# Will this change to a Trainium2 kernel pass its check?

The kernel runs 3 model parts in a row (stable3, qwenmoe, mobilellm) on the 8 cores of one Trainium2 chip. It is written with Tile and Bass and kept as a source tree under src/, which a build step joins into one file. The check builds it, runs it in the instruction-level simulator with the race detector on, and compares the outputs with a reference. The source before the change passes.

## The change

~~~diff
--- a/src/qwenmoe/config.py
+++ b/src/qwenmoe/config.py
@@ -20,10 +20,9 @@
 def loads_in(ins):
     out = []
     for e in range(EXPERTS):
-        for name in ("gate", "up"):
-            w = matrix(ins, name, e).rearrange("(c p j) n -> p c (j n)", p=128, j=J)
-            for h in range(HALVES):
-                src = w[:, STEP * h:STEP * h + STEP]
+        for h in range(HALVES):
+            for name in ("gate", "up"):
+                src = matrix(ins, name, e).rearrange("(c p j) n -> p c (j n)", p=128, j=J)[:, STEP * h:STEP * h + STEP]
                 out.append(Load(f"qw_{name}{e}{h}", [128, STEP, J * F], lambda t, src=src: [(t[:], src)]))
     return out
 def loads_down(ins, part):
--- a/src/qwenmoe/experts.py
+++ b/src/qwenmoe/experts.py
@@ -1,18 +1,18 @@
 from src.common.flip import flip
 from src.common.gated import scaled_times, silu
 from src.common.products import along
-from src.qwenmoe.config import CHUNKS, EXPERTS, F, GATE, HALVES, HID, J, SCALES, STEP, UP
-def matmuls(kit, e, name, ready=()):
+from src.qwenmoe.config import CHUNKS, EXPERTS, F, GATE, HID, J, SCALES, STEP, UP
+def matmuls(kit, e, h, ready=()):
     mem, stream = kit.mem, kit.stream
-    out = mem.bank[(GATE if name == "gate" else UP)[e % 2]][:96, 0:F]
-    for h in range(HALVES):
-        load = f"qw_{name}{e}{h}"
-        w = stream.wait(kit.nc.tensor, load)
-        for c in range(STEP * h, STEP * h + STEP):
-            if ready and c % 2 == 0:
-                ready[c // 2][0].wait(kit.nc.tensor, ready[c // 2][1])
-            for j in range(J):
-                [mm] = along(kit, [out], mem["ht2"][:, J * c + j, :], [w[:, c % STEP, F * j:F * j + F]], c == j == 0, c == CHUNKS - 1 and j == J - 1)
+    outs = [mem.bank[banks[e % 2]][:96, 0:F] for banks in (GATE, UP)]
+    loads = [f"qw_{name}{e}{h}" for name in ("gate", "up")]
+    ws = [stream.wait(kit.nc.tensor, load) for load in loads]
+    for c in range(STEP * h, STEP * h + STEP):
+        if ready and c % 2 == 0:
+            ready[c // 2][0].wait(kit.nc.tensor, ready[c // 2][1])
+        for j in range(J):
+            mms = along(kit, outs, mem["ht2"][:, J * c + j, :], [w[:, c % STEP, F * j:F * j + F] for w in ws], c == j == 0, c == CHUNKS - 1 and j == J - 1)
+    for mm, load in zip(mms, loads):
         stream.free(mm, load)
 def factor(kit, e):
     return kit.mem["stat"][:96, SCALES + e:SCALES + e + 1]
--- a/src/qwenmoe/layer.py
+++ b/src/qwenmoe/layer.py
@@ -20,27 +20,25 @@
             free = [(dve, hid[e - 2])] if e > 1 else []
             for line, count in free:
                 line.wait(nc.tensor, count)
-            experts.matmuls(kit, e, "gate", () if e else ready)
+            experts.matmuls(kit, e, 0, () if e else ready)
             if e:
                 hid.append(experts.turn(kit, e - 1, shown[e - 1]))
             if e == 1:
                 down.seed_a(kit, 1)
             if e > 1:
                 down.matmuls_a(kit, 0, e - 2, hid[e - 2])
-            experts.matmuls(kit, e, "up")
+            experts.matmuls(kit, e, 1, () if e else ready)
             shown.append(experts.rows(kit, e, scaled, free))
         last = EXPERTS - 1
-        down.matmuls_a(kit, 1, 0)
+        down.matmuls_a(kit, 0, last - 1, hid[last - 1])
         hid.append(experts.turn(kit, last, shown[last]))
-        down.matmuls_a(kit, 1, 1, hid[1])
-        down.matmuls_a(kit, 0, last - 1, hid[last - 1])
         stored = halves.store(kit, DOWN_A[0], down.matmuls_a(kit, 0, last, hid[last]), mem["part_a0"])
         ends(sec, stored, *(mem[t] for t in (*ROWS, "ht2", "silu2", "rows2", "hid2", "gates_in", "part_a0", "place", "y0", "tab16", "gain2",
                                              "sq2", "stat", "x_all", "minus_half")), *mem.bank)
 def second_half(kit):
     mem = kit.mem
     with section(kit, "qw_second") as sec:
-        for e in range(2, EXPERTS):
+        for e in range(EXPERTS):
             done = down.matmuls_a(kit, 1, e)
         ends(sec, halves.store(kit, DOWN_A[1], done, mem["part_a1"]), mem["hid2"], mem["part_a1"], *(mem.bank[b] for b in DOWN_A[1]))
 
--- a/src/stable3/config.py
+++ b/src/stable3/config.py
@@ -13,8 +13,8 @@
     out = []
     for c in range(CHUNKS):
         for name in ("gate", "up"):
-            w = ins[f"stable3_w_{name}"].rearrange("(c p j) n -> c p (j n)", p=128, j=J)[c]
-            out.append(Load(f"st_{name}{c}", [128, J * F], lambda t, w=w: [(t[:], w)]))
+            w = ins[f"stable3_w_{name}"].rearrange("(c j p) n -> c p j n", p=128, j=J)[c]
+            out.append(Load(f"st_{name}{c}", [128, J, F], lambda t, w=w: [(t[:], w)]))
     wd = ins["stable3_w_down"]
     for d, tiles in enumerate(DOWN_LOADS):
         rows, first = HID[tiles[0]], 128 * tiles[0]
--- a/src/stable3/gate_up.py
+++ b/src/stable3/gate_up.py
@@ -1,6 +1,6 @@
 from src.common.gated import silu, times
 from src.common.products import Spot, across
-from src.stable3.config import CHUNKS, F, GATE, HID, J, TILES, UP
+from src.stable3.config import CHUNKS, GATE, HID, J, TILES, UP
 def spots(mem, banks):
     return [Spot(mem.bank[banks[m // 4]], HID[m], 96 * (m % 4)) for m in range(7)]
 def matmuls(kit, ht_ready):
@@ -16,7 +16,7 @@
             def chunk(js, ms):
                 mm = None
                 for j in js:
-                    cols = [w[:, F * j + 128 * m:F * j + 128 * m + HID[m]] for m in ms]
+                    cols = [w[:, j, 128 * m:128 * m + HID[m]] for m in ms]
                     mm = across(kit, [places[m] for m in ms], cols, mem["ht1"][:, J * c + j, :], c == j == 0, J * c + j == TILES - 1)
                 return mm
             if c < CHUNKS - 1:
--- a/src/stable3/norm.py
+++ b/src/stable3/norm.py
@@ -11,7 +11,7 @@
     act.inc(nc.scalar.copy(out=mem["tab16"][:, 0:MAIN_W], in_=mem["tab32"][:, 0:MAIN_W]))
     made = act.inc(nc.scalar.mul(kit.c16["eighth"], kit.c32["ident"][:, 0:96], 0.125))
     act.wait(nc.tensor, made)
-    op, ps = flip(kit, VEC, [mem["vec_in"][:, j:512:J] for j in range(J)], 10)
+    op, ps = flip(kit, VEC, [mem["vec_in"][:, 128 * j:128 * j + 128] for j in range(J)], 10)
     pe.wait(nc.scalar, pe.inc(op))
     for v in range(2):
         src = ps[:, 0:40].rearrange("p (j v c) -> p v c j", j=J, v=2)[:, v]
@@ -44,7 +44,7 @@
         dve.wait(nc.tensor, zs[c])
         if c == 4:
             ready[0][0].wait(nc.tensor, ready[0][1])
-        op, ps = flip(kit, FLIP[c % 4], [z[:, 512 * c + j:512 * c + 512:J] for j in range(J)], 96)
+        op, ps = flip(kit, FLIP[c % 4], [z[:, 512 * c + 128 * j:512 * c + 128 * j + 128] for j in range(J)], 96)
         flipped = pe.inc(op)
         eng, line = ((nc.vector, dve), (nc.scalar, act))[c % 2]
         pe.wait(eng, flipped)
~~~

## Review

The change reorders the weight loads, the gate and up products and the second down half of qwenmoe, and the row layout of stable3. Which files make up src/?

~~~text
$ wc -l src/*
    1 src/NAME
  206 src/build.py
   65 src/common/arena.py
   30 src/common/consts.py
   17 src/common/evacuate.py
   87 src/common/exchange.py
    9 src/common/flip.py
   13 src/common/gated.py
   17 src/common/halves.py
   12 src/common/kit.py
   30 src/common/lines.py
   19 src/common/outputs.py
   15 src/common/products.py
    7 src/common/rms.py
   26 src/common/shards.py
   82 src/common/stream.py
   65 src/common/vectors.py
    3 src/common/warm.py
    6 src/main.py
   42 src/mobilellm/attend.py
   45 src/mobilellm/config.py
   17 src/mobilellm/finish.py
   30 src/mobilellm/keys.py
   61 src/mobilellm/mlp.py
   35 src/mobilellm/out.py
   57 src/mobilellm/project.py
   58 src/mobilellm/queries.py
   47 src/mobilellm/softmax.py
   36 src/qwenmoe/config.py
   42 src/qwenmoe/down.py
   32 src/qwenmoe/experts.py
   57 src/qwenmoe/fill.py
   13 src/qwenmoe/head.py
   45 src/qwenmoe/layer.py
   13 src/qwenmoe/scale.py
   22 src/qwenmoe/tokens.py
   84 src/schedule.py
   23 src/stable3/config.py
   21 src/stable3/down.py
   41 src/stable3/gate_up.py
   38 src/stable3/layer.py
   62 src/stable3/norm.py
   14 src/stable3/rest.py
 1645 total
~~~

The listing shows 43 files with the qwenmoe and stable3 folders and common helpers. How does qwenmoe/layer.py order the expert loop, the a-half of down and the release of tiles before the change?

~~~text
$ cat -n src/qwenmoe/layer.py | sed -n '1,45p'
1	from src.common import halves
2	from src.common.evacuate import ends
3	from src.common.lines import section
4	from src.common.warm import warm
5	from src.qwenmoe import down, experts, scale, tokens
6	from src.qwenmoe.config import DOWN_A, DOWN_B, EXPERTS, ROWS, UP
7	def run(kit, upto):
8	    nc, mem, lines, dve = kit.nc, kit.mem, kit.lines, kit.lines["dve"]
9	    with section(kit, "qwenmoe") as sec:
10	        for name in ("sparse", "kt"):
11	            sec.ends(lines["pool"], lines["pool"].inc(nc.gpsimd.memset(mem[name][:], 0.0)), mem[name])
12	        kit.stream.issue(upto)
13	        down.seed_a(kit, 0)
14	        warm(kit, DOWN_B[1], 22)
15	        warm(kit, UP[0], 2)
16	        ready = tokens.features(kit)
17	        scaled = scale.factors(kit)
18	        shown, hid = [], []
19	        for e in range(EXPERTS):
20	            free = [(dve, hid[e - 2])] if e > 1 else []
21	            for line, count in free:
22	                line.wait(nc.tensor, count)
23	            experts.matmuls(kit, e, "gate", () if e else ready)
24	            if e:
25	                hid.append(experts.turn(kit, e - 1, shown[e - 1]))
26	            if e == 1:
27	                down.seed_a(kit, 1)
28	            if e > 1:
29	                down.matmuls_a(kit, 0, e - 2, hid[e - 2])
30	            experts.matmuls(kit, e, "up")
31	            shown.append(experts.rows(kit, e, scaled, free))
32	        last = EXPERTS - 1
33	        down.matmuls_a(kit, 1, 0)
34	        hid.append(experts.turn(kit, last, shown[last]))
35	        down.matmuls_a(kit, 1, 1, hid[1])
36	        down.matmuls_a(kit, 0, last - 1, hid[last - 1])
37	        stored = halves.store(kit, DOWN_A[0], down.matmuls_a(kit, 0, last, hid[last]), mem["part_a0"])
38	        ends(sec, stored, *(mem[t] for t in (*ROWS, "ht2", "silu2", "rows2", "hid2", "gates_in", "part_a0", "place", "y0", "tab16", "gain2",
39	                                             "sq2", "stat", "x_all", "minus_half")), *mem.bank)
40	def second_half(kit):
41	    mem = kit.mem
42	    with section(kit, "qw_second") as sec:
43	        for e in range(2, EXPERTS):
44	            done = down.matmuls_a(kit, 1, e)
45	        ends(sec, halves.store(kit, DOWN_A[1], done, mem["part_a1"]), mem["hid2"], mem["part_a1"], *(mem.bank[b] for b in DOWN_A[1]))
~~~

The listing shows src/qwenmoe/down.py with 42 lines. What does matmuls_a wait for, which banks does it write, and what does seed_a do with parts 0 and 1?

~~~text
$ cat -n src/qwenmoe/down.py | sed -n '1,42p'
1	from src.common.halves import beside, blocks, spot
2	from src.common.products import along
3	from src.qwenmoe.config import B, DOWN_A, DOWN_B, EXPERTS, HID
4	def pieces(first, width):
5	    out, a = [], first
6	    while a < first + width:
7	        end = min(first + width, (a // 512 + 1) * 512)
8	        out.append((a - first, a // 512, a % 512, end - a))
9	        a = end
10	    return out
11	def seed_a(kit, half):
12	    mem, banks = kit.mem, DOWN_A[half]
13	    for b, g, first in blocks():
14	        for at, n, src, width in pieces(first, 288):
15	            beside(kit, spot(kit, banks, b, g, at, width), g, mem["place"][:, n, 48 * half:48 * half + 48], mem["y0"][:, src:src + width], at == 0, False)
16	def matmuls_a(kit, half, e, hid_ready=None):
17	    nc, mem, pe, stream = kit.nc, kit.mem, kit.lines["pe"], kit.stream
18	    done, load = [], f"qw_down_a{e}"
19	    w = stream.wait(nc.tensor, load)
20	    if hid_ready:
21	        kit.lines["dve"].wait(nc.tensor, hid_ready)
22	    def some(m, which, stop=False):
23	        mm = None
24	        for b, g, first in which:
25	            mm = beside(kit, spot(kit, DOWN_A[half], b, g), g, mem["hid2"][:HID[m], 3 * e + m, 48 * half:48 * half + 48],
26	                        w[:HID[m], m, first:first + 288], False, stop)
27	        return mm
28	    if e < EXPERTS - 1:
29	        mm = [some(m, blocks()) for m in range(3)][-1]
30	    else:
31	        for b in range(2):
32	            mm = [some(m, blocks()[2 * b:2 * b + 2], m == 2) for m in range(3)][-1]
33	            done += [(kit.lines["freed"], stream.count_of(load))] if half and b else [(pe, pe.inc(mm))]
34	    if half:
35	        stream.free(mm, load)
36	    return done
37	def seed(kit):
38	    mm = None
39	    for bank, (first, width) in zip(DOWN_B, B):
40	        for at, n, src, wide in pieces(first, width):
41	            [mm] = along(kit, [kit.mem.bank[bank][:96, at:at + wide]], kit.mem["place"][:, n, :], [kit.mem["y0"][:, src:src + wide]], at == 0, False)
42	    return mm
~~~

The listing shows src/qwenmoe/config.py with 36 lines. Which banks, halves, steps and loads does it set?

~~~text
$ cat -n src/qwenmoe/config.py | sed -n '1,36p'
1	from src.common.stream import Load, columns
2	D, F = 2048, 352
3	EXPERTS = 4
4	J = 2
5	TILES = 16
6	CHUNKS = TILES // J
7	HID = [128, 128, 96]
8	FOLD = (0, 1)
9	TURNS = (2, 3, 6, 7)
10	GATE, UP = (0, 2), (1, 3)
11	SCALES = 53
12	HALVES = 2
13	STEP = CHUNKS // HALVES
14	A = 1152
15	B = [(1152, 448), (1600, 448)]
16	DOWN_A, DOWN_B = ((4, 5), (6, 7)), (5, 6)
17	ROWS = ("y0_0", "y0_1", "y0_2", "y0_3")
18	def matrix(ins, name, e):
19	    return ins[f"qwenmoe_w_{name}"][e] if e < 3 else ins[f"qwenmoe_w_s{name[0]}"]
20	def loads_in(ins):
21	    out = []
22	    for e in range(EXPERTS):
23	        for name in ("gate", "up"):
24	            w = matrix(ins, name, e).rearrange("(c p j) n -> p c (j n)", p=128, j=J)
25	            for h in range(HALVES):
26	                src = w[:, STEP * h:STEP * h + STEP]
27	                out.append(Load(f"qw_{name}{e}{h}", [128, STEP, J * F], lambda t, src=src: [(t[:], src)]))
28	    return out
29	def loads_down(ins, part):
30	    first, end, count = {"a": (0, A, 1), "b": (A, D, 1)}[part]
31	    out = []
32	    for e in range(EXPERTS):
33	        w = matrix(ins, "down", e)[:, first:end]
34	        main, tail = w[0:256].rearrange("(k p) n -> p k n", p=128), w[256:352]
35	        out.append(Load(f"qw_down_{part}{e}", [128, 3, end - first], lambda t, main=main, tail=tail: columns(t[:, 0:2, :], main, count) + [(t[:96, 2, :], tail)]))
36	    return out
~~~

The listing shows src/common/stream.py with 82 lines. How are load slots assigned, waited for and freed, and does the order of frees matter?

~~~text
$ cat -n src/common/stream.py | sed -n '1,80p'
1	from dataclasses import dataclass, field
2	from src.common.arena import RING, size_of
3	from src.common.kit import BF16
4	from src.common.lines import Line
5	SEMS = 8
6	def columns(dst, src, count):
7	    n = dst.shape[2] // count
8	    return [(dst[:, :, n * i:n * i + n], src[:, :, n * i:n * i + n]) for i in range(count)]
9	@dataclass
10	class Load:
11	    name: str
12	    shape: list
13	    pieces: object
14	    tensor: object = None
15	    ready: int = 0
16	    line: object = None
17	    after: int = 0
18	    dmas: list = field(default_factory=list)
19	class Stream:
20	    def __init__(self, kit, loads, frees):
21	        self.kit, self.loads, self.issued, self.frees, self.released = kit, loads, 0, frees, 0
22	        assert sorted(frees) == sorted(ld.name for ld in loads)
23	        self.by_name = {ld.name: ld for ld in loads}
24	        self.lines = [Line(kit.tc, f"load{i}") for i in range(SEMS)]
25	        for line in self.lines:
26	            kit.lines[line.name] = line
27	        self.freed = kit.lines["freed"] = Line(kit.tc, "freed")
28	        self.plan()
29	    def plan(self):
30	        at, spans, counts = 0, [], [0] * SEMS
31	        for i, ld in enumerate(self.loads):
32	            n = size_of(ld.shape, BF16)
33	            if at + n > RING:
34	                at = 0
35	            ld.tensor = self.kit.mem.put(f"w{i}", ld.shape, BF16, self.kit.mem.ring_at + at)
36	            ld.after = max([0] + [self.count_of(self.loads[k].name) for k, (a, b) in enumerate(spans) if a < at + n and at < b])
37	            spans.append((at, at + n))
38	            at += n
39	            ld.line, ld.dmas = self.lines[i % SEMS], ld.pieces(ld.tensor)
40	            counts[i % SEMS] += 16 * len(ld.dmas)
41	            ld.ready = counts[i % SEMS]
42	        for i in range(1, len(self.loads)):
43	            self.loads[i].after = max(self.loads[i].after, self.loads[i - 1].after)
44	    def issue(self, upto, hold=None):
45	        sync = self.kit.nc.sync
46	        for line, count in hold or ():
47	            line.wait(sync, count)
48	        last = self.loads.index(self.by_name[upto])
49	        while self.issued <= last:
50	            ld = self.loads[self.issued]
51	            if ld.after:
52	                self.freed.wait(sync, ld.after)
53	            if self.issued >= SEMS:
54	                ld.line.wait(sync, self.loads[self.issued - SEMS].ready)
55	            for dst, src in ld.dmas:
56	                count = ld.line.inc(sync.dma_start(out=dst, in_=src), 16)
57	            assert count == ld.ready
58	            self.issued += 1
59	    def wait(self, engine, name):
60	        ld = self.by_name[name]
61	        if ld.ready > ld.line.entry:
62	            ld.line.wait(engine, ld.ready)
63	        self.read.add(name)
64	        return ld.tensor
65	    def free(self, inst, name):
66	        assert self.frees[self.released] == name, (name, self.frees[self.released])
67	        self.released += 1
68	        self.freed.inc(inst)
69	    def count_of(self, name):
70	        return self.frees.index(name) + 1
71	    def begin(self):
72	        self.first, self.read = (self.released, self.issued), set()
73	    def ends(self, sec):
74	        for i in range(self.first[0], self.released):
75	            sec.ends(self.freed, i + 1, self.by_name[self.frees[i]].tensor)
76	        for ld in self.loads[self.first[1]:self.issued]:
77	            if ld.name not in self.frees[:self.released]:
78	                sec.ends(ld.line, ld.ready, ld.tensor)
79	        for name in sorted(self.read - {*self.frees[:self.released]}):
80	            for line in (self.kit.lines["pe"], self.freed):
~~~

The listing shows src/schedule.py with 84 lines. In which order are loads queued, and where are the sections placed?

~~~text
$ cat -n src/schedule.py | sed -n '1,80p'
1	from concourse.engine_type import EngineType
2	from src.common import consts, outputs, vectors
3	from src.common.arena import Arena
4	from src.common.exchange import Exchange, mine_pieces, row_pieces
5	from src.common.kit import Kit
6	from src.common.lines import Line, section
7	from src.common.stream import Stream
8	from src.mobilellm import attend, finish, keys, mlp, out, project
9	from src.mobilellm import config as mobilellm_config
10	from src.mobilellm.config import MINE
11	from src.qwenmoe import config as qwenmoe_config
12	from src.qwenmoe import head
13	from src.qwenmoe import layer as qwenmoe
14	from src.qwenmoe.fill import Fill
15	from src.stable3 import config as stable3_config
16	from src.stable3 import layer as stable3
17	from src.stable3 import rest as stable3_rest
18	def loads(ins):
19	    into, a, b = qwenmoe_config.loads_in(ins), qwenmoe_config.loads_down(ins, "a"), qwenmoe_config.loads_down(ins, "b")
20	    return (stable3_config.loads(ins) + into[:8] + a[:1] + into[8:12] + a[1:2] + into[12:] + a[2:]
21	            + mobilellm_config.loads_project(ins) + mobilellm_config.loads_past(ins, "k") + b[:1] + mobilellm_config.loads_past(ins, "v")
22	            + mobilellm_config.loads_out(ins) + b[1:] + stable3_rest.loads(ins) + mobilellm_config.loads_mlp(ins))
23	def frees(names):
24	    first = [n for n in names if n.startswith("st_") and n != "st_rest" or n.startswith(("qw_gate", "qw_up"))]
25	    return first + ["qw_down_a0", "qw_down_a1", "qw_down_a2", "qw_down_a3", "mo_qkv", "mo_k", "qw_down_b0", "mo_v", "qw_down_b1", "mo_o",
26	                    "qw_down_b2", "qw_down_b3", "st_rest", "mo_gate", "mo_up", "mo_down"]
27	def run(tc, ins, outs):
28	    kit = Kit(tc, ins, outs)
29	    mem = kit.mem = Arena(kit.nc)
30	    kit.lines = {name: Line(tc, name) for name in ("xin", "tab", "vin", "small", "place", "pe", "act", "dve", "pool")}
31	    with mem.stack, tc.manual_schedule(engines={EngineType.Pool, EngineType.SP}), Exchange(kit) as x:
32	        stream = loads(ins)
33	        kit.stream = Stream(kit, stream, frees([ld.name for ld in stream]))
34	        consts.embed(kit)
35	        first_layer(kit, mem, x)
36	        second_layer(kit, mem, x)
37	        third_layer(kit, mem, x)
38	def first_layer(kit, mem, x):
39	    stable3.run(kit, "qw_up31")
40	    x.at("y0 parts").rows_to_owners((mem["got1"][:], mem["part1"][:]))
41	def second_layer(kit, mem, x):
42	    vectors.spread(kit)
43	    head.run(kit)
44	    x.at("y0").owned_to_all([mem[name] for name in qwenmoe_config.ROWS], mem["y0"], 512)
45	    qwenmoe.run(kit, "mo_v")
46	    x.at("y1 parts").halves_to_owners(mem["gotf"], mem["part_a0"], hold=True)
47	def third_layer(kit, mem, x):
48	    nc, outs = kit.nc, kit.outs
49	    kit.fill = Fill(kit)
50	    qwenmoe.second_half(kit)
51	    filled(kit, "y1", 1)
52	    project.run(kit, "mo_down")
53	    x.at("qkv parts").sequences_to_owners(mem["gq"], mem["pq"])
54	    x.at("second parts").halves_to_owners(mem["gots"], mem["part_a1"])
55	    keys.run(kit)
56	    attend.run(kit)
57	    x.at("mix").slots_to_all(mem["mt_all"], mem["mt"])
58	    filled(kit, "mix", 11)
59	    outputs.mine(kit, "y1r", ("gotf", "gots"), 1)
60	    out.run(kit)
61	    x.at("h4").mine_to_all(mem["h4a"], mem["h4b"], mem["pay"])
62	    x.at("h4 sums").row_to_all(mem["ss_all"], mem["ss_row"])
63	    x.at("early rows").to_rank0([p for h in range(2) for p in mine_pieces(mem["out1"][48 * h:48 * h + 48], mem["y1r"][:, h, :], MINE)])
64	    filled(kit, "h4", 13, ("b", "o"))
65	    x.at("rest parts").rows_to_owners((mem["got2"][:], mem["part_b"][:]), (mem["got_o"][:], mem["part_o"][:]))
66	    mlp.run(kit)
67	    x.at("mlp parts").halves_to_owners(mem["got4"], mem["part4"])
68	    nc.sync.dma_start(out=outs[1][:, 0:1152], in_=mem["out1"][:])
69	    for n, name in enumerate(qwenmoe_config.ROWS):
70	        nc.sync.dma_start(out=outs[0][:, 512 * n:512 * n + 512], in_=mem[name][:])
71	    outputs.rows(kit, "y1b", "got2", 0, 2, 448, 6, "dve")
72	    outputs.rows(kit, "y0r", "got_o", 0, 1, 512, 7, "act")
73	    x.at("rest rows").to_rank0(row_pieces(mem["out1b"], mem["y1b"], 2, 448) + row_pieces(mem["out0b"], mem["y0r"], 1, 512))
74	    finish.run(kit)
75	    x.at("y2 rows").to_rank0(mine_pieces(mem["out2"], mem["y2"], MINE))
76	    nc.sync.dma_start(out=outs[1][:, 1152:], in_=mem["out1b"][:])
77	    nc.sync.dma_start(out=outs[0][:, 2048:], in_=mem["out0b"][:])
78	    nc.sync.dma_start(out=outs[2][:, :], in_=mem["out2"][:])
79	def filled(kit, name, steps, stores=()):
80	    with section(kit, f"fill_{name}") as sec:
~~~

Stream.issue lines 51 and 52 hold SP on freed counts, lines 53 and 54 on the count of an earlier load, and the change moves frees of qw_down_a0 and a1 into qw_second. Hazards: SP blocked on those frees, a lost hid2 wait, pairwise frees, stale stable3 layout. Stream.plan places loads in a ring of RING bytes from the arena. What is RING?

~~~text
$ cat -n src/common/arena.py | sed -n '1,65p'
1	from contextlib import ExitStack
2	from src.common.consts import WIDTH
3	from src.common.kit import BF16, F32
4	FIXED = {
5	    "tab32": ([128, WIDTH], F32), "tab16": ([128, WIDTH], BF16), "place": ([128, 4, 96], BF16), "minus_half": ([128, 12], F32),
6	    "gain2": ([128, 16], F32), "ga": ([128, 2], F32), "gm": ([128, 2], F32), "turn": ([128, 128], BF16),
7	    "stat": ([128, 64], F32),
8	    "x_all": ([96, 2560], BF16), "hid1": ([128, 7, 96], BF16), "y0": ([128, 512], BF16), "hid2": ([128, 12, 96], BF16),
9	    "y0_0": ([96, 512], BF16), "y0_1": ([96, 512], BF16), "y0_2": ([96, 512], BF16), "y0_3": ([96, 512], BF16), "part_o": ([96, 512], BF16),
10	    "got2": ([96, 896], BF16), "gots": ([96, 4, 144], BF16), "y1r": ([48, 2, 144], BF16), "got_o": ([96, 512], BF16), "y1b": ([64, 448], BF16), "y0r": ([32, 512], BF16),
11	    "qkv_tail": ([16, 1920], BF16), "xt": ([128, 2, 48], BF16), "xg": ([128, 2, 48], BF16), "sq3": ([128, 2, 48], F32),
12	    "p": ([128, 193], F32), "pb": ([128, 193], BF16), "pt": ([96, 2, 128], BF16), "dg": ([128, 120], BF16), "pn": ([6, 120], BF16),
13	    "mt": ([128, 9, 6], BF16), "x2": ([128, 2, 48], F32), "sq4": ([128, 2, 48], F32),
14	    "pay": ([128, 2, 48], BF16), "ss_row": ([1, 48], F32), "rdiag": ([48, 48], F32), "r4": ([128, 48], F32), "gate4": ([128, 144], F32), "up4": ([128, 144], F32),
15	    "silu4": ([128, 144], F32), "hid4": ([128, 3, 48], BF16), "y2": ([48, 144], BF16),
16	    "gotf": ([96, 4, 144], BF16), "gq": ([48, 1922], BF16), "mt_all": ([128, 8, 54], BF16), "ss_all": ([8, 48], F32), "h4a": ([128, 8, 48], BF16),
17	    "h4b": ([128, 48], BF16), "got4": ([96, 4, 144], BF16),
18	    "out0b": ([96, 512], BF16), "out1": ([96, 1152], BF16), "out1b": ([96, 896], BF16), "out2": ([48, 1152], BF16),
19	}
20	ZONES = {
21	    "low": {
22	        "z1": (0, [96, 2560], BF16), "ht1": (5120, [128, 20, 96], BF16), "silu1": (8960, [128, 672], F32), "part1": (11648, [96, 2048], BF16),
23	        "kt": (0, [128, 18, 194], BF16), "sparse": (7008, [128, 18 * 38], BF16), "pq": (11840, [112, 962], BF16),
24	    },
25	    "high": {
26	        "turn_parts": (1408, [128, 2, 128], F32), "place32": (4480, [128, 4, 96], F32),
27	        "silu2": (0, [96, 2, 352], F32), "rows2": (2816, [96, 2, 352], BF16),
28	    },
29	    "rows": {
30	        "vec_in": (0, [10, 512], BF16), "rows": (1024, [8, 864], BF16), "gates_in": (2752, [96, 3], BF16), "vec1f": (2784, [128, 2, 20], F32),
31	        "qk": (0, [128, 384], BF16), "v_new": (768, [32, 384], BF16), "qt": (1536, [128, 3, 4, 6], BF16),
32	    },
33	    "parts": {
34	        "got1": (0, [96, 2048], BF16), "sq2": (0, [96, 2048], BF16),
35	        "part_a0": (0, [112, 576], BF16), "part_a1": (1152, [112, 576], BF16), "part_b": (2304, [96, 896], BF16),
36	    },
37	    "tokens": {"ht2": (0, [128, 16, 96], BF16), "part4": (768, [112, 576], BF16)},
38	}
39	RING = 118 * 1024
40	def size_of(shape, dtype):
41	    n = 4 if dtype == F32 else 2
42	    for d in shape[1:]:
43	        n *= d
44	    return -(-n // 32) * 32
45	class Arena:
46	    def __init__(self, nc):
47	        self.nc, self.stack, self.t = nc, ExitStack(), {}
48	        self.start = -(-nc.sbuf_base // 32) * 32
49	        at = 0
50	        for name, (shape, dtype) in FIXED.items():
51	            self.put(name, shape, dtype, at)
52	            at += size_of(shape, dtype)
53	        for uses in ZONES.values():
54	            for name, (offset, shape, dtype) in uses.items():
55	                self.put(name, shape, dtype, at + offset)
56	            at += max(offset + size_of(shape, dtype) for offset, shape, dtype in uses.values())
57	        self.ring_at = at
58	        self.total = at + RING
59	        self.fence = self.stack.enter_context(nc.sbuf_tensor("arena", [128, self.total // 2], BF16))
60	        self.bank = [self.stack.enter_context(nc.psum_tensor(f"bank{i}", [128, 512], F32)) for i in range(8)]
61	    def put(self, name, shape, dtype, at):
62	        self.t[name] = self.nc.alloc_sbuf_tensor_at(name, shape, dtype, offset=self.start + at)
63	        return self.t[name]
64	    def __getitem__(self, name):
65	        return self.t[name]
~~~

schedule.py queues loads of mobilellm after the a loads, with mo_v last in qwenmoe.run. What shapes do mo_qkv, mo_k and mo_v have?

~~~text
$ cat -n src/mobilellm/config.py | sed -n '1,45p'
1	from src.common.stream import Load, columns
2	D, MINE = 1152, 144
3	SEQ, GROUPS, HEADS, E = 6, 6, 3, 64
4	PAIRS = SEQ * GROUPS // 2
5	BAND = 5
6	PITCH = 38
7	KEYS = 193
8	NEW = 96
9	TILES = 9
10	def row_of(i):
11	    return 32 * (i // BAND) + 6 * (i % BAND)
12	HID = 3
13	ROWS_MINE = [(0, 128), (128, 16)]
14	PROJECT = (0, 1, 2)
15	UPPER = 64
16	SUMS = 960
17	LOWER = 962
18	PQ_AT = (0, LOWER, 384, LOWER + 384, 768, LOWER + 768)
19	XT, SQ = 3, 3
20	KEY_FLIP = (0, 1)
21	QK, V, SS, FLIP, ROT, SCORES, MIX, PN = (0, 3), 1, 2, 4, 7, 0, 2, 1
22	def both(ap):
23	    return ap[:, 0:128].rearrange("p (i t) -> p i t", i=2)[:, :, 0:48]
24	def loads_project(ins):
25	    return [Load("mo_qkv", [128, 1920], lambda t: pieces_project(ins, t, 0))]
26	def pieces_project(ins, t, i):
27	    (first, rows), out, at = ROWS_MINE[i], [], 0
28	    for name, width in (("q", D), ("k", 384), ("v", 384)):
29	        out.append((t[:rows, at:at + width], ins[f"mobilellm_w_{name}"][first:first + rows, :]))
30	        at += width
31	    return out
32	def loads_past(ins, name):
33	    src = ins[f"mobilellm_{name}_past"].rearrange("b g (p h) e -> p (b g) (h e)", h=2)
34	    return [Load(f"mo_{name}", [96, 36, 128], lambda t: [(t[:, i:i + 9], src[:, i:i + 9]) for i in range(0, 36, 9)])]
35	def loads_out(ins):
36	    src = ins["mobilellm_w_o"].rearrange("(k p) n -> p k n", p=128)
37	    return [Load("mo_o", [128, TILES, MINE], lambda t: [(t[:], src)])]
38	def loads_mlp(ins):
39	    out = []
40	    for name in ("gate", "up"):
41	        w = ins[f"mobilellm_w_{name}"].rearrange("(r f) n -> r f n", f=MINE)
42	        main, rest = w[:, 0:128].rearrange("r p n -> p r n"), w[:, 128:MINE]
43	        out.append(Load(f"mo_{name}", [128, TILES, 384], lambda t, main=main, rest=rest: [(t[:, 0:8, :], main), (t[:, 8, :], rest)]))
44	    wd = ins["mobilellm_w_down"].rearrange("(k p) n -> p k n", p=128)
45	    return out + [Load("mo_down", [128, HID, D], lambda t: columns(t[:], wd, 3))]
~~~

schedule.py queues stable3 loads first. What shapes and how many loads does stable3/config.py give, so that the ring offsets can be worked out?

~~~text
$ cat -n src/stable3/config.py | sed -n '1,23p'
1	from src.common.stream import Load
2	D, F = 2560, 864
3	CHUNKS, J = 5, 4
4	TILES = CHUNKS * J
5	HID = [128] * 6 + [96]
6	GATE, UP = (0, 1), (2, 3)
7	FLIP = (4, 5, 6, 7)
8	VEC = 0
9	DOWN = (4, 5, 6, 7)
10	MAIN = 2048
11	DOWN_LOADS = [(0, 1), (2, 3), (4,), (5,), (6,)]
12	def loads(ins):
13	    out = []
14	    for c in range(CHUNKS):
15	        for name in ("gate", "up"):
16	            w = ins[f"stable3_w_{name}"].rearrange("(c p j) n -> c p (j n)", p=128, j=J)[c]
17	            out.append(Load(f"st_{name}{c}", [128, J * F], lambda t, w=w: [(t[:], w)]))
18	    wd = ins["stable3_w_down"]
19	    for d, tiles in enumerate(DOWN_LOADS):
20	        rows, first = HID[tiles[0]], 128 * tiles[0]
21	        src = wd[first:first + rows * len(tiles), 0:MAIN].rearrange("(k p) n -> p k n", p=rows)
22	        out.append(Load(f"st_down{d}", [rows, len(tiles), MAIN], lambda t, src=src: [(t[:], src)]))
23	    return out
~~~

Ring sums from printed sizes: mo_v lands at 0 to 9216, over the fifth and sixth qwenmoe loads, count 21, below 32 for qw_down_a0, so SP stays free in qwenmoe. The changed matmuls hands two outputs to along and takes one instruction per output for the frees. Does along return one matmul per output, in order, with start and stop for each?

~~~text
$ cat -n src/common/products.py | sed -n '1,15p'
1	def across(kit, spots, weights, tokens, first, last):
2	    mm = None
3	    for spot, w in zip(spots, weights):
4	        mm = kit.nc.tensor.matmul(spot.ap, lhsT=w, rhs=tokens, start=first and spot.opens, stop=last, skip_group_check=True)
5	    return mm
6	class Spot:
7	    def __init__(self, bank, rows, at, width=96):
8	        self.ap, self.opens = bank[:rows, at:at + width], at == 0
9	def along(kit, outs, hidden, rows, start, stop):
10	    return [kit.nc.tensor.matmul(out, lhsT=hidden, rhs=row, start=start, stop=stop, skip_group_check=True) for out, row in zip(outs, rows)]
11	def fold(kit, bank, sel, parts, width, opens=True):
12	    mm = None
13	    for n, part in enumerate(parts):
14	        mm = kit.nc.tensor.matmul(bank[32 * n:32 * n + 32, 0:width], lhsT=sel, rhs=part, start=opens, stop=True, tile_position=(0, 32 * n))
15	    return mm
~~~

along returns one matmul per output in order. The value risk in stable3 rests on the order that the flips, vec_in and weights use. How does stable3/layer.py load vec_in?

~~~text
$ cat -n src/stable3/layer.py | sed -n '1,38p'
1	from src.common import vectors
2	from src.common.consts import MAIN_W
3	from src.common.lines import section
4	from src.stable3 import down, gate_up, norm
5	def run(kit, upto):
6	    nc, mem, lines = kit.nc, kit.mem, kit.lines
7	    with section(kit, "stable3") as sec:
8	        kit.x_ready = lines["xin"].inc(nc.sync.dma_start(out=mem["x_all"][:], in_=kit.ins["stable3_x"][:, :]), 16)
9	        lines["tab"].inc(nc.sync.dma_start(out=mem["tab32"][:, 0:MAIN_W], in_=kit.tables[0][:, :]), 16)
10	        for i, name in enumerate(("stable3_g_m", "stable3_b_m")):
11	            src = kit.ins[name].rearrange("(c f) -> c f", c=5)
12	            lines["vin"].inc(nc.scalar.dma_start(out=mem["vec_in"][5 * i:5 * i + 5, :], in_=src), 16)
13	        pool = lines["pool"]
14	        pool.wait(nc.gpsimd, pool.inc(nc.gpsimd.memset(mem["minus_half"][:], -0.5)))
15	        kit.stream.issue("st_down4")
16	        vectors.load(kit)
17	        std = norm.stats(kit)
18	        vectors.made(kit)
19	        for name in ("out0b", "out1", "out1b", "out2"):
20	            sec.ends(pool, pool.inc(nc.gpsimd.memset(mem[name][:], 0.0)), mem[name])
21	        vec = norm.gains(kit)
22	        ready = norm.features(kit, std, vec)
23	        up_done = gate_up.matmuls(kit, ready)
24	        down.seed(kit)
25	        hid = gate_up.hidden(kit, up_done)
26	        done = down.matmuls(kit, hid)
27	        down.store(kit, done)
28	        kit.stream.issue(upto)
29	        for line in (lines["act"], lines["dve"]):
30	            for name in ("x_all", "stat", "z1", "ht1", "silu1", "hid1", "part1", "tab16", "tab32", "vec_in", "vec1f", "minus_half"):
31	                sec.ends(line, line.total, mem[name])
32	            for b in range(8):
33	                sec.ends(line, line.total, mem.bank[b])
34	        for name in ("rows", "gates_in", "qkv_tail"):
35	            sec.ends(lines["small"], lines["small"].total, mem[name])
36	        for name in ("tab16", "tab32", "place32", "ga", "gm"):
37	            sec.ends(pool, pool.total, mem[name])
38	        sec.ends(lines["place"], lines["place"].total, mem["place32"])
~~~

stable3/layer.py line 11 splits vec_in as c f without permuting. The norm flips call flip with four column slices. Does flip place slice j at columns rows*j, and does it demand a stride, so that contiguous slices keep the same output layout?

~~~text
$ cat -n src/common/flip.py | sed -n '1,9p'
1	from src.common.kit import BF16
2	def flip(kit, bank, views, width, pitch=None):
3	    ps = kit.mem.bank[bank][:].bitcast(BF16)
4	    op = None
5	    for i, view in enumerate(views):
6	        at = (pitch or width) * i
7	        rows, cols = view.shape[0], view.shape[1]
8	        op = kit.nc.tensor.transpose(ps[:cols, at:at + width], view, kit.c16["ident"][:rows, 0:width])
9	    return op, ps
~~~

With no pitch, as in the norm flips, flip keeps slice j at columns width times j. How section entry orders qw_second stays open, as does hold in the y1 exchange. Does the changed kernel pass on these lines?

## Verdict

1. The change pairs gate and up per half, moves the half-1 down products of matmuls_a into qw_second, and gives stable3 contiguous rows.
2. SP: the heaviest risk is a load issued in qwenmoe needing qw_down_a0's free, now in qw_second. With RING 120832, a0 lies at 22528 to 29440. mo_v wraps to 0 to 9216, over the fifth and sixth qwenmoe loads: count 15 + 6 = 21, against 32 for a0. No cycle.
3. Pairs: loads_in, the frees list and matmuls agree on gate, up per half. products.py line 10 returns one matmul per output.
4. The hid[e - 2] wait precedes both products.
5. qw_second: how section entry orders it and what hold does were not read, so this stays open with small weight.
6. Values: flips, vec_in and weights all use 512c + 128j + p; qwenmoe keeps its own layout. Likely passes.

Forecast: passes.

## The check

~~~text
tile_stack_stable3_qwenmoe_mobilellm.py: 41 modules, 1478 lines
Relative error of output 0 in the simulator: 3.066e-03
Relative error of output 1 in the simulator: 4.717e-03
Relative error of output 2 in the simulator: 6.170e-03
1 passed
~~~

## What the pass rests on

The changed kernel passes, with errors 3.066e-03, 4.717e-03 and 6.170e-03. The safety seems to rest most on the load limit mo_v in schedule.py line 45, since frees of qw_down_a0 now come in qw_second. Where do the docs speak of a section's done counts?

~~~text
$ grep -rnE 'tile_critical|done=' docs
(library or docs, not printed)
~~~

Which lines of lib/concourse/tile.py describe done counts?

~~~text
$ grep -rnE 'critical|done=|alloc_semaphore' lib/concourse/tile.py
(library or docs, not printed)
~~~

No line of tile.py in that list describes done; the docs list pointed to docs/trainium-docs/programming-models/02-tile.md lines 118 to 160. What do these lines say of a section's done counts?

~~~text
$ cat -n docs/trainium-docs/programming-models/02-tile.md | sed -n '116,172p'
(library or docs, not printed)
~~~

The ready list in expert 0's second half is the wait that the split had to carry over. Does the check report unordered ht2 accesses once it is gone?

The change splits each expert's products by half, so ready[2] and ready[3] now reach PE through the ready argument of the second call in layer.py. For expert 0 they order PE's reads of ht2 tiles 8 to 15 after the DVE multiplies in tokens.py. The first half meets ready[0] and ready[1] alone, and no other DVE wait stands on PE between the halves. Without the argument PE reads those tiles with nothing ordering the DVE writes, so the race detector should name ht2.

~~~diff
--- a/src/qwenmoe/layer.py
+++ b/src/qwenmoe/layer.py
@@ -27,7 +27,7 @@
                 down.seed_a(kit, 1)
             if e > 1:
                 down.matmuls_a(kit, 0, e - 2, hid[e - 2])
-            experts.matmuls(kit, e, 1, () if e else ready)
+            experts.matmuls(kit, e, 1)
             shown.append(experts.rows(kit, e, scaled, free))
         last = EXPERTS - 1
         down.matmuls_a(kit, 0, last - 1, hid[last - 1])
~~~

Likely a data race: the build should succeed, and in the simulator the race detector should report a RaceCondition on ht2 between a DVE write in tokens.py line 20 and a PE matmul read in expert 0's second half.

~~~text
tile_stack_stable3_qwenmoe_mobilellm.py: 41 modules, 1478 lines
E   concourse.bass_interp.WorkerRaceCondition: Worker process crashed during simulation: 3 (exit code 1), 7 (exit code 1), 8 (exit code 1)
E   Worker 3 raised bass_rust.RaceCondition: Single-core race (core 2)
E   READ(timed_kernel/ht2_173) without proper synchronization with prior op WRITE(timed_kernel/ht2_173) which is DVE instruction #43, but this READ is only synchronized with DVE instructions through #42.
E   Prior Instruction I-963 : DVE TensorTensor wait:S[pe]>=16 out=[dt.bfloat16@timed_kernel/ht2_173_set+768:[[1536, 128], [1, 384]]] in=[dt.bfloat16@bank6_set:[[1024, 128], [1, 384]], dt.float32@timed_kernel/gain2_98_set+8:[[16, 128], [1, 4], [0, 96]]] op=AluOpType.mult  update:S[dve]++1 layer=timed_kernel
E   Current Instruction I-1000 :  PE Matmult wait:S[load1]>=48 out=[dt.float32@bank0_set:[[512, 96], [1, 352]]] in=[dt.bfloat16@timed_kernel/w17_197_set:[[2816, 128], [1, 352]], dt.bfloat16@timed_kernel/ht2_173_set+768:[[1536, 128], [1, 96]]] start_tensor_calc=False stop_tensor_calc=False tile_size=(128, 128) tile_position=(0, 0)  layer=timed_kernel
E   Prior WRITE AP: PhysicalAccessPattern(ap=[[1536, 128], [1, 384]], offset=768, dtype=dt.bfloat16, dynamic_ap_info=None, memref='timed_kernel/ht2_173', memsetref='timed_kernel/ht2_173_set', shape_register=None, bass_ap=None)
E   Current READ AP: PhysicalAccessPattern(ap=[[1536, 128], [1, 96]], offset=768, dtype=dt.bfloat16, dynamic_ap_info=None, memref='timed_kernel/ht2_173', memsetref='timed_kernel/ht2_173_set', shape_register=None, bass_ap=None)
E   Shadow view of prior WRITE:742
E   Shadow view of current READ:775
E   Prior Instruction Traceback:
E     File "test_sim_stack_stable3_qwenmoe_mobilellm.py", line 1161, in test_tile_stack_stable3_qwenmoe_mobilellm
E       _rtest()
E     File "test_sim_stack_stable3_qwenmoe_mobilellm.py", line 867, in test_tile_stack_stable3_qwenmoe_mobilellm
E       _ret = tile_stack_stable3_qwenmoe_mobilellm_kernel(tc, ins, outs)
E     File "src/main.py:6, in tile_stack_stable3_qwenmoe_mobilellm_kernel
E       schedule__run(tc, ins, outs)
E     File "src/schedule.py:36, in schedule__run
E       schedule__second_layer(kit, mem, x)
E     File "src/schedule.py:45, in schedule__second_layer
E       qwenmoe_layer__run(kit, "mo_v")
E     File "src/qwenmoe/layer.py:16, in qwenmoe_layer__run
E       ready = qwenmoe_tokens__features(kit)
E     File "src/qwenmoe/tokens.py:20, in qwenmoe_tokens__features
E       op = nc.vector.tensor_tensor(out=ht[:, qwenmoe_tokens__GROUP * g:qwenmoe_tokens__GROUP * g + qwenmoe_tokens__GROUP, :], in0=ps[:, 0:96 * qwenmoe_tokens__GROUP].rearrange("p (k t) -> p k t", k=qwenmoe_tokens__GROUP), in1=gains, op=common_kit__ALU.mult)
E   Current Instruction Traceback:
E     File "test_sim_stack_stable3_qwenmoe_mobilellm.py", line 1161, in test_tile_stack_stable3_qwenmoe_mobilellm
E       _rtest()
E     File "test_sim_stack_stable3_qwenmoe_mobilellm.py", line 867, in test_tile_stack_stable3_qwenmoe_mobilellm
E       _ret = tile_stack_stable3_qwenmoe_mobilellm_kernel(tc, ins, outs)
E     File "src/main.py:6, in tile_stack_stable3_qwenmoe_mobilellm_kernel
E       schedule__run(tc, ins, outs)
E     File "src/schedule.py:36, in schedule__run
E       schedule__second_layer(kit, mem, x)
E     File "src/schedule.py:45, in schedule__second_layer
E       qwenmoe_layer__run(kit, "mo_v")
E     File "src/qwenmoe/layer.py:30, in qwenmoe_layer__run
E       qwenmoe_experts__matmuls(kit, e, 1)
E     File "src/qwenmoe/experts.py:14, in qwenmoe_experts__matmuls
E       mms = common_products__along(kit, outs, mem["ht2"][:, qwenmoe_config__J * c + j, :], [w[:, c % qwenmoe_config__STEP, qwenmoe_config__F * j:qwenmoe_config__F * j + qwenmoe_config__F] for w in ws], c == j == 0, c == qwenmoe_config__CHUNKS - 1 and j == qwenmoe_config__J - 1)
E     File "src/common/products.py:10, in common_products__along
E       return [kit.nc.tensor.matmul(out, lhsT=hidden, rhs=row, start=start, stop=stop, skip_group_check=True) for out, row in zip(outs, rows)]
E   caused by RuntimeError: in instruction I-1000: OpDebugInfo(OpDebugInfoData { op_name: None, tensorizer_id: None, filename: Some("tile_stack_stable3_qwenmoe_mobilellm.py"), lineno: Some(434), bass_funcname: Some("common_products__along"), kernel_name: Some("test_tile_stack_stable3_qwenmoe_mobilellm:timed_kernel"), 
E   (The other workers' errors are in this exception's `raised`, and on stderr.)
1 failed
~~~

## Why

In src/qwenmoe/layer.py the changed call for expert 0's second half still passes ready, so PE waits on ready[2] before it reads ht2 from tile 8 on. With that argument the kernel passed; without it the race detector reported a RaceCondition: PE's read of ht2 at offset 768 was synchronized with DVE instructions through #42, while the write, from tokens.py line 20, was #43. The message shows the gap for ready[2]; ready[3] went with the same edit and is not isolated. The runs also do not isolate the down products moved to qw_second, the paired frees or stable3's row layout.

In these runs, expert 0's reads of ht2 held where PE waited for each group's ready count before reading that group, and failed where the second half lost those waits.

Read before the verdict: src/qwenmoe/layer.py:1-45, src/qwenmoe/down.py:1-42, src/qwenmoe/config.py:1-36, src/common/stream.py:1-80, src/schedule.py:1-80, src/common/arena.py:1-65, src/mobilellm/config.py:1-45, src/stable3/config.py:1-23, src/common/products.py:1-15, src/stable3/layer.py:1-38, src/common/flip.py:1-9.
